# Will this change to a Trainium2 kernel pass its check?

The kernel runs 3 model parts in a row (lintf, moonenc, read2) on the 8 cores of one Trainium2 chip. It is written with Tile and Bass and kept as a source tree under src/, which a build step joins into one file. The check builds it, runs it in the instruction-level simulator with the race detector on, and compares the outputs with a reference. The source before the change passes.

## The change

~~~diff
--- a/src/moonenc/attend.py
+++ b/src/moonenc/attend.py
@@ -3,25 +3,24 @@
 from src.moonenc import config as C
 def heads(K, l):
     pe, act, dve, M, T = K.pe, K.act, K.dve, K.m, K.mm
-    x = M.qkvA
+    x, pe0 = M.qkvA, l * C.PE_B
     pe.wait_ge(T.land_qkv[l], 16)
-    k0, k1, q = (banks.half(K.pairs, n)[:52] for n in (4, 5, 6))
-    for n, out in enumerate((k0, k1)):
-        mm.turn(pe, K.c.ident, [(out[:, i * P : (i + 1) * P], x[:, 3 * n + i, 52:104]) for i in range(3)]).then_inc(T.peB, 1)
-    mm.turn(pe, K.c.ident, [(q[:, i * P : (i + 1) * P], x[:, i, 0:52]) for i in range(6)]).then_inc(T.peB, 1)
-    dve.wait_ge(T.peB, l * C.PE_B + 1)
-    dve.tensor_copy(M.kT[:52, :384], k0[:, :384]).then_inc(T.dvB, 1)
-    act.wait_ge(T.peB, l * C.PE_B + 2)
+    k0, k1, q0, q1 = (banks.half(K.pairs, n)[:52] for n in (4, 5, 7, 6))
+    for out, tiles, cols in ((k0, range(3), slice(52, 104)), (k1, range(3, 6), slice(52, 104)), (q0, range(1), slice(0, 52)), (q1, range(1, 6), slice(0, 52))):
+        pairs = [(out[:, n * P : (n + 1) * P], x[:, i, cols]) for n, i in enumerate(tiles)]
+        mm.turn(pe, K.c.ident, pairs).then_inc(T.peB, 1)
+    act.wait_ge(T.peB, pe0 + 2)
     act.activation(M.kT[:52, 384:], k1[:, :384], AF.Copy).then_inc(T.acB, 1)
-    dve.wait_ge(T.peB, l * C.PE_B + 3)
-    dve.tensor_copy(M.qT[:52], q[:, :768]).then_inc(T.dvB, 1)
+    for n, (dst, src) in enumerate(((M.kT[:52, :384], k0[:, :384]), (M.qT[:52, :P], q0[:, :P]), (M.qT[:52, P:], q1[:, : 5 * P]))):
+        dve.wait_ge(T.peB, pe0 + (1, 3, 4)[n])
+        dve.tensor_copy(dst, src).then_inc(T.dvB, 1)
 def moved(l, i):
     on_act = sum(t <= i for t in C.ON_ACT)
     return l * len(C.ON_ACT) + on_act, l * (6 - len(C.ON_ACT)) + i + 1 - on_act
 def scores(K, l, i):
     pe, M, T = K.pe, K.m, K.mm
-    if i == 0:
-        pe.wait_ge(T.dvB, l * C.DV_B + 2)
+    if i < 2:
+        pe.wait_ge(T.dvB, l * C.DV_B + 2 + i)
         pe.wait_ge(T.acB, l * C.AC_B + 1)
     if i >= 2:
         pe.wait_ge(T.ex, 6 * l + i - 1)
@@ -71,16 +70,15 @@
     dve.wait_ge(T.ex, 6 * l + 6)
     dve.reciprocal(M.rs[:], M.rs[:]).then_inc(T.dvB, 1)
     dve.wait_ge(T.va, 6 * l + 6)
-    dve.wait_ge(T.dvB, l * C.DV_B + 3)
+    dve.wait_ge(T.dvB, l * C.DV_B + 4)
     out = banks.bank(K.pairs, 6)[:, :312].rearrange("p (i e) -> p i e", e=52)
     dve.tensor_tensor(M.mix[:], out, M.rs[:].unsqueeze(2).to_broadcast([P, 6, 52]), OP.mult).then_inc(T.dvB, 1)
-    pool.wait_ge(T.dvB, l * C.DV_B + 4)
+    pool.wait_ge(T.dvB, l * C.DV_B + 5)
     exchange.scatter(pool, M.mixA[:], M.mix[:], T.land_mix[l], getattr(T, f"out_mix{l}"), "R (S r) i e -> S (i r) R e", r=16)
 def run(K, l):
     def spin(count):
         warm.spin(K.pe, K.c.ident, banks.bank(K.pairs, 7), count)
     heads(K, l)
-    spin(1)
     for i in range(2):
         scores(K, l, i)
         row_max(K, l, i)
--- a/src/moonenc/config.py
+++ b/src/moonenc/config.py
@@ -7,6 +7,6 @@
 GAIN, VEC = 32, 32
 ROW = 64
 PE_A, AC_A, DV_A, PO_A = 5, 5, 12, 1
-PE_B, AC_B, DV_B = 3, 1, 4
+PE_B, AC_B, DV_B = 4, 1, 5
 PE_C, AC_C, DV_C, PO_C = 8, 5, 9, 1
 
--- a/src/moonenc/program.py
+++ b/src/moonenc/program.py
@@ -34,21 +34,23 @@
         project.turn_by_position(K, l)
         if l == 0:
             late.window(K, LC.LATE_WINDOWS[1])
+            spin(4, 5)
             late.send(K, 0)
             late.wait_all(K, K.pe, LC.LATE_WINDOWS[1].stop)
         else:
             fill.window(K, WINDOWS[2])
+            spin(4, 2)
             fill.wait_all(K, K.pe, WINDOWS[2].stop)
         attend.run(K, l)
         if l == 0:
             late.window(K, LC.LATE_WINDOWS[2])
-            mlp.merge(K, l, lambda: late.window(K, LC.LATE_WINDOWS[3]))
+            mlp.merge(K, l, lambda: (late.window(K, LC.LATE_WINDOWS[3]), spin(5, 3)))
             late.send(K, 1)
             late.wait_all(K, K.pe, 12)
         else:
             fill.window(K, WINDOWS[3])
             late.total(K, 1)
-            mlp.merge(K, l, lambda: (fill.window(K, WINDOWS[4]), K.pe.wait_ge(K.lm.y, 3)))
+            mlp.merge(K, l, lambda: (fill.window(K, WINDOWS[4]), spin(4, 2), K.pe.wait_ge(K.lm.y, 3)))
             fill.wait_all(K, K.pe, WINDOWS[4].stop)
         mlp.hidden(K, l)
         mlp.second(K, l)
--- a/src/read2/program.py
+++ b/src/read2/program.py
@@ -1,9 +1,11 @@
+from src.common import banks, warm
 from src.read2 import combine, fill, mlp, readout
 from src.read2.config import WINDOWS
 def enter(K):
     K.dve.wait_ge(K.mm.dvC, 18)
     mlp.enter(K)
     fill.window(K, WINDOWS[5])
+    warm.spin(K.pe, K.c.ident, banks.bank(K.pairs, 4), 5)
     mlp.hidden(K)
     mlp.partial(K)
     fill.window(K, WINDOWS[6])
~~~

## Review

The diff splits the query turn in src/moonenc/attend.py into two PSUM halves, numbers 7 and 6, and renumbers PE_B and DV_B. In lines 1 to 80 of that file, which waits on T.dvB, T.peB and T.acB stand there, and which banks do the scores, the row maxima and the mix write or read?

~~~text
$ cat -n src/moonenc/attend.py | sed -n '1,80p'
1	from src.common import banks, exchange, mm, softmax, warm
2	from src.common.names import AF, OP, P
3	from src.moonenc import config as C
4	def heads(K, l):
5	    pe, act, dve, M, T = K.pe, K.act, K.dve, K.m, K.mm
6	    x = M.qkvA
7	    pe.wait_ge(T.land_qkv[l], 16)
8	    k0, k1, q = (banks.half(K.pairs, n)[:52] for n in (4, 5, 6))
9	    for n, out in enumerate((k0, k1)):
10	        mm.turn(pe, K.c.ident, [(out[:, i * P : (i + 1) * P], x[:, 3 * n + i, 52:104]) for i in range(3)]).then_inc(T.peB, 1)
11	    mm.turn(pe, K.c.ident, [(q[:, i * P : (i + 1) * P], x[:, i, 0:52]) for i in range(6)]).then_inc(T.peB, 1)
12	    dve.wait_ge(T.peB, l * C.PE_B + 1)
13	    dve.tensor_copy(M.kT[:52, :384], k0[:, :384]).then_inc(T.dvB, 1)
14	    act.wait_ge(T.peB, l * C.PE_B + 2)
15	    act.activation(M.kT[:52, 384:], k1[:, :384], AF.Copy).then_inc(T.acB, 1)
16	    dve.wait_ge(T.peB, l * C.PE_B + 3)
17	    dve.tensor_copy(M.qT[:52], q[:, :768]).then_inc(T.dvB, 1)
18	def moved(l, i):
19	    on_act = sum(t <= i for t in C.ON_ACT)
20	    return l * len(C.ON_ACT) + on_act, l * (6 - len(C.ON_ACT)) + i + 1 - on_act
21	def scores(K, l, i):
22	    pe, M, T = K.pe, K.m, K.mm
23	    if i == 0:
24	        pe.wait_ge(T.dvB, l * C.DV_B + 2)
25	        pe.wait_ge(T.acB, l * C.AC_B + 1)
26	    if i >= 2:
27	        pe.wait_ge(T.ex, 6 * l + i - 1)
28	    for n in range(2):
29	        out = K.pairs[i % 2][:, n, :384]
30	        last = pe.matmul(out, M.qT[:, i * P : (i + 1) * P], M.kT[:, n * 384 : (n + 1) * 384], start=True, stop=True)
31	    last.then_inc(T.sc, 1)
32	def row_max(K, l, i):
33	    K.dve.wait_ge(K.mm.sc, 6 * l + i + 1)
34	    softmax.minus_max(K.dve, K.m.nm[:, i : i + 1], K.pairs[i % 2][:, :, :384]).then_inc(K.mm.mx, 1)
35	def weights(K, l, i):
36	    act, M, T = K.act, K.m, K.mm
37	    act.wait_ge(T.mx, 6 * l + i + 1)
38	    if i >= 2:
39	        act.wait_ge(T.tn, 6 * l + i - 1)
40	    pr = M.pr[:, i % 2, :].rearrange("p (n k) -> p n k", n=2)
41	    softmax.exps(act, pr, K.pairs[i % 2][:, :, :384], M.nm[:, i : i + 1], M.rs[:, i : i + 1]).then_inc(T.ex, 1)
42	def turned(K, l, i):
43	    pe, T = K.pe, K.mm
44	    pe.wait_ge(T.ex, 6 * l + i + 1)
45	    if i >= 2:
46	        a, d = moved(l, i - 2)
47	        pe.wait_ge(T.eva, a)
48	        pe.wait_ge(T.evd, d)
49	    out = banks.half(K.pairs, 4 + i % 2)
50	    pr = K.m.pr[:, i % 2, :]
51	    mm.turn(pe, K.c.ident, [(out[:, t * P : (t + 1) * P], pr[:, t * P : (t + 1) * P]) for t in range(6)]).then_inc(T.tn, 1)
52	def out_of_psum(K, l, i):
53	    T, src, dst = K.mm, banks.half(K.pairs, 4 + i % 2)[:, :768], K.m.pT[:, i % 2].rearrange("p t q -> p (t q)")
54	    engine = K.act if i in C.ON_ACT else K.dve
55	    engine.wait_ge(T.tn, 6 * l + i + 1)
56	    if i >= 2:
57	        engine.wait_ge(T.va, 6 * l + i - 1)
58	    if i in C.ON_ACT:
59	        K.act.activation(dst, src, AF.Copy).then_inc(T.eva, 1)
60	    else:
61	        K.dve.tensor_copy(dst, src).then_inc(T.evd, 1)
62	def values(K, l, i):
63	    pe, M, T = K.pe, K.m, K.mm
64	    a, d = moved(l, i)
65	    pe.wait_ge(T.eva, a)
66	    pe.wait_ge(T.evd, d)
67	    out = banks.bank(K.pairs, 6)[:, i * 52 : (i + 1) * 52]
68	    mm.chain(pe, out, [(M.pT[:, i % 2, t, :], M.qkvA[:, t, 104:156]) for t in range(6)]).then_inc(T.va, 1)
69	def divided(K, l):
70	    dve, pool, M, T = K.dve, K.pool, K.m, K.mm
71	    dve.wait_ge(T.ex, 6 * l + 6)
72	    dve.reciprocal(M.rs[:], M.rs[:]).then_inc(T.dvB, 1)
73	    dve.wait_ge(T.va, 6 * l + 6)
74	    dve.wait_ge(T.dvB, l * C.DV_B + 3)
75	    out = banks.bank(K.pairs, 6)[:, :312].rearrange("p (i e) -> p i e", e=52)
76	    dve.tensor_tensor(M.mix[:], out, M.rs[:].unsqueeze(2).to_broadcast([P, 6, 52]), OP.mult).then_inc(T.dvB, 1)
77	    pool.wait_ge(T.dvB, l * C.DV_B + 4)
78	    exchange.scatter(pool, M.mixA[:], M.mix[:], T.land_mix[l], getattr(T, f"out_mix{l}"), "R (S r) i e -> S (i r) R e", r=16)
79	def run(K, l):
80	    def spin(count):
~~~

The file shows halves 4, 5, 6 for the turns, banks.half(4 + i % 2) for turned and out_of_psum and banks.bank(6) for the values, and banks.bank(7) for the warm spin in run. The imports on line 1 name src.common.banks. Hazards so far: half 7 against bank 6, halves against bank numbers in spin calls, and dvB and peB counts. Which bytes do half n and bank n name?

~~~text
$ cat -n src/common/banks.py | sed -n '1,20p'
1	from src.common.names import BF, F32, P
2	def place(nc):
3	    return [nc.alloc_psum_tensor(f"pair{k}", [P, 2, 512], F32) for k in range(4)]
4	def bank(pairs, k):
5	    return pairs[k // 2][:, k % 2, :]
6	def half(pairs, k):
7	    return pairs[k // 2][:, k % 2, :].bitcast(BF)
~~~

Both bank(n) and half(n) name PSUM bank n of one pair array, half being a bitcast view, so half 7 lies on the bank that spin in run uses and half 6 lies on the bank of values. From line 79 of src/moonenc/attend.py on: at what places in run does spin or values follow heads, and with which waits between?

~~~text
$ cat -n src/moonenc/attend.py | sed -n '79,120p'
79	def run(K, l):
80	    def spin(count):
81	        warm.spin(K.pe, K.c.ident, banks.bank(K.pairs, 7), count)
82	    heads(K, l)
83	    spin(1)
84	    for i in range(2):
85	        scores(K, l, i)
86	        row_max(K, l, i)
87	    spin(3)
88	    for i in range(C.TILES):
89	        weights(K, l, i)
90	        if i and i - 1 in C.ON_ACT:
91	            out_of_psum(K, l, i - 1)
92	        if i + 2 < C.TILES:
93	            scores(K, l, i + 2)
94	            row_max(K, l, i + 2)
95	        turned(K, l, i)
96	        if i not in C.ON_ACT:
97	            out_of_psum(K, l, i)
98	        if i:
99	            values(K, l, i - 1)
100	    values(K, l, C.TILES - 1)
101	    divided(K, l)
102	    K.act.preload_act_table(AF.Gelu_apprx_tanh)
~~~

Line 87 spins on bank 7 after both scores calls, whose new wait l*DV_B+2 covers the q0 copy and +3 the q1 copy, so that later spin is guarded on the PE. Still open: who held bank 7 and bank 6 before heads, and what banks the new spin(4, 5), spin(4, 2) and spin(5, 3) hit. How does src/moonenc/program.py define spin and what surrounds each hunk?

~~~text
$ cat -n src/moonenc/program.py | sed -n '1,70p'
1	from src.common import banks, warm
2	from src.lintf import config as LC
3	from src.lintf import late
4	from src.moonenc import attend, mlp, normed, project
5	from src.moonenc import config as C
6	from src.read2 import fill
7	from src.read2.config import WINDOWS
8	def prepare(K):
9	    K.pool.memset(K.m.hM[96:, 3, :], 1.0).then_inc(K.mm.vec, 1)
10	    for n, t in enumerate((K.m.qT, K.m.kT)):
11	        K.pool.wait_ge(K.mm.vec, 3 + n)
12	        K.pool.memset(t[:], 0.0).then_inc(K.mm.vec, 1)
13	def run(K):
14	    M, T = K.m, K.mm
15	    def spin(bank, count):
16	        warm.spin(K.pe, K.c.ident, banks.bank(K.pairs, bank), count)
17	    for n, sends in (("ready", 1), ("mix", 1), ("h", 4), ("p", 4)):
18	        K.pool.wait_ge(getattr(K.lm, "out_" + n), 16 * sends)
19	    K.pool.sem_inc(T.vec, 1)
20	    for e in (K.pe, K.act, K.dve):
21	        e.wait_ge(T.vec, 6)
22	    fill.wait_all(K, K.pe, WINDOWS[0].stop)
23	    for l in range(2):
24	        K.dve.wait_ge(K.lm.y if l == 0 else T.dvC, 1 if l == 0 else C.DV_C)
25	        normed.rows(K, M.x0 if l == 0 else M.x[:], T.dvA, T.poA, l * C.PO_A, l * C.DV_A)
26	        if l == 0:
27	            late.window(K, LC.LATE_WINDOWS[0])
28	        else:
29	            fill.window(K, WINDOWS[1])
30	            spin(4, 3)
31	        normed.turned(K, M.hT, C.GAIN + 2 * l, 0, T.peA, T.acA, T.dvA, l * C.PE_A, l * C.AC_A, l * C.DV_A)
32	        spin(4, 2)
33	        project.sums(K, l)
34	        project.turn_by_position(K, l)
35	        if l == 0:
36	            late.window(K, LC.LATE_WINDOWS[1])
37	            late.send(K, 0)
38	            late.wait_all(K, K.pe, LC.LATE_WINDOWS[1].stop)
39	        else:
40	            fill.window(K, WINDOWS[2])
41	            fill.wait_all(K, K.pe, WINDOWS[2].stop)
42	        attend.run(K, l)
43	        if l == 0:
44	            late.window(K, LC.LATE_WINDOWS[2])
45	            mlp.merge(K, l, lambda: late.window(K, LC.LATE_WINDOWS[3]))
46	            late.send(K, 1)
47	            late.wait_all(K, K.pe, 12)
48	        else:
49	            fill.window(K, WINDOWS[3])
50	            late.total(K, 1)
51	            mlp.merge(K, l, lambda: (fill.window(K, WINDOWS[4]), K.pe.wait_ge(K.lm.y, 3)))
52	            fill.wait_all(K, K.pe, WINDOWS[4].stop)
53	        mlp.hidden(K, l)
54	        mlp.second(K, l)
~~~

The file defines spin(bank, count) on the PE alone, and the new spins follow late.window or fill.window on banks 4 and 5, with no wait between. Line 6 imports src.read2.fill, whose window and wait_all surround the hunks of layer 1. Which PSUM banks does a fill window write on the PE, which engine reads them, and what does wait_all make the PE wait for?

~~~text
$ cat -n src/read2/fill.py | sed -n '1,60p'
1	from src.common import banks, gaps, mm
2	from src.common.names import AF, P
3	from src.common.stream import RING
4	from src.read2 import config as C
5	from src.order import N
6	def wait_all(K, engine, units):
7	    gaps.wait_all(engine, K.rm.fd, K.rm.fa, C.FILL, units)
8	def turns(K, units):
9	    pe, R = K.pe, K.r
10	    for u in units:
11	        g, b = (u // 4, u % 4) if u < 24 else (u - 24, 4)
12	        gaps.wait_bank(pe, K.rm.fd, K.rm.fa, C.FILL, u)
13	        load = N[f"r.tab{g}"]
14	        pe.wait_ge(K.ring[load % RING], 16 * (load // RING + 1))
15	        out = banks.half(K.pairs, C.FILL[u][0])
16	        if b < 4:
17	            pairs = [(out[:, t * P : (t + 1) * P], R.tab[:, g * C.TILES + t, b * P : (b + 1) * P]) for t in range(C.TILES)]
18	        else:
19	            pairs = [(out[64 * (t // 4) : 64 * (t // 4) + 64, (t % 4) * P : (t % 4 + 1) * P], R.tab[:, g * C.TILES + t, 512:]) for t in range(C.TILES)]
20	        mm.turn(pe, K.c.ident, pairs).then_inc(K.rm.fp, 1)
21	def out(K, units, engine):
22	    R = K.r
23	    for u in units:
24	        if C.FILL[u][1] != engine:
25	            continue
26	        g, b = (u // 4, u % 4) if u < 24 else (u - 24, 4)
27	        src = banks.half(K.pairs, C.FILL[u][0])
28	        dst, src = (R.tabT[:, C.SLOT[g], b, :], src) if b < 4 else (R.tab4[:, g, :], src[:, :512])
29	        if engine == "dve":
30	            K.dve.wait_ge(K.rm.fp, u + 1)
31	            K.dve.tensor_copy(dst, src).then_inc(K.rm.fd, 1)
32	        else:
33	            K.act.wait_ge(K.rm.fp, u + 1)
34	            K.act.activation(dst, src, AF.Copy).then_inc(K.rm.fa, 1)
35	def window(K, units):
36	    turns(K, units)
37	    out(K, units, "act")
38	    out(K, units, "dve")
~~~

Each fill unit is turned on the PE into half C.FILL[u][0] and copied out by act or dve, C.FILL[u][1]; line 12 waits before reusing a bank. Line 4 takes FILL from src/read2/config.py, and the new spins after fill windows follow WINDOWS[2], WINDOWS[4] and WINDOWS[5]. Which banks do those windows fill, so that a spin on bank 4 may overwrite a unit not yet copied?

~~~text
$ cat -n src/read2/config.py | sed -n '1,40p'
1	D, WIDE, EXTRA, HID, OWN, EPS = 576, 416, 160, 192, 16, 1e-6
2	KB, KP = 6, 96
3	GROUPS, TILES = 6, 8
4	HALF = 288
5	SLOT = (1, 2, 3, 0, 4, 5)
6	_WINDOWS = (
7	    ((5, "act"), (6, "dve"), (5, "act")),
8	    ((5, "act"), (7, "act")), ((5, "act"), (7, "dve"), (6, "dve"), (5, "act"), (7, "dve"), (6, "act")), ((4, "act"),),
9	    ((5, "act"), (7, "act"), (6, "act")),
10	    ((5, "act"), (7, "act"), (6, "act"), (5, "dve"), (7, "dve"), (6, "dve")), ((6, "act"), (7, "dve"), (6, "act"), (7, "dve")),
11	    ((6, "act"), (7, "dve"), (6, "act"), (7, "dve"), (6, "act")),
12	)
13	FILL = sum(_WINDOWS, ())
14	_ENDS = [sum(map(len, _WINDOWS[: n + 1])) for n in range(len(_WINDOWS))]
15	WINDOWS = [range(end - len(w), end) for w, end in zip(_WINDOWS, _ENDS)]
~~~

Line 8 shows that the one unit of WINDOWS[3] sits on bank 4 and is copied by act; WINDOWS[2], [4] and [5] use banks 5, 6 and 7. The hunk at src/moonenc/program.py line 51 spins on bank 4 inside the callable given to mlp.merge after WINDOWS[3]. Does the PE in merge wait for act or for the fill count before that callable, and which banks does merge use?

~~~text
$ cat -n src/moonenc/mlp.py | sed -n '1,60p'
1	from src.common import banks, mm, warm
2	from src.common.names import AF, OP, P
3	from src.common.stream import RING
4	from src.moonenc import config as C
5	from src.moonenc import normed
6	from src.order import N
7	def wait_load(K, name):
8	    n = N["m." + name]
9	    K.pe.wait_ge(K.ring[n % RING], 16 * (n // RING + 1))
10	def merge(K, l, meanwhile):
11	    pe, dve, M, T = K.pe, K.dve, K.m, K.mm
12	    pe0, dv0 = l * C.PE_C, l * C.DV_C
13	    pe.wait_ge(T.land_mix[l], 16)
14	    x = M.mixA[:].rearrange("p s e -> p (s e)").rearrange("p (c b) -> p b c", b=4)
15	    out = banks.half(K.pairs, 0)
16	    mm.turn(pe, K.c.ident, [(out[: C.KP, b * C.OWN : (b + 1) * C.OWN], x[:, b, :]) for b in range(4)]).then_inc(T.peC, 1)
17	    dve.wait_ge(T.peC, pe0 + 1)
18	    dve.tensor_copy(M.mT[:].rearrange("p b t -> p (b t)"), out[: C.KP, : 4 * C.OWN]).then_inc(T.dvC, 1)
19	    wait_load(K, f"wo{l}")
20	    warm.spin(pe, K.c.ident, banks.bank(K.pairs, 6), 1)
21	    pe.wait_ge(T.dvC, dv0 + 1)
22	    acc = banks.bank(K.pairs, 1)[: C.OWN, : C.D]
23	    mm.chain(pe, acc, [(M.mT[:, b, :], M.w["o"][:, b, :]) for b in range(C.KB)]).then_inc(T.peC, 1)
24	    dve.wait_ge(T.peC, pe0 + 2)
25	    dve.tensor_tensor(M.x[:], acc, M.x0 if l == 0 else M.x[:], OP.add).then_inc(T.dvC, 1)
26	    dve.wait_ge(T.dvC, dv0 + 2)
27	    meanwhile()
28	    normed.rows(K, M.x[:], T.dvC, T.poC, l * C.PO_C, dv0 + 2)
29	    normed.turned(K, M.hM, C.GAIN + 2 * l + 1, 1, T.peC, T.acC, T.dvC, pe0 + 2, l * C.AC_C, dv0 + 2)
30	def hidden(K, l):
31	    pe, act, M, T = K.pe, K.act, K.m, K.mm
32	    wait_load(K, f"up{l}")
33	    wait_load(K, f"b_up{l}")
34	    warm.spin(pe, K.c.ident, banks.bank(K.pairs, 6), 1)
35	    pe.wait_ge(T.dvC, l * C.DV_C + 8)
36	    pe.wait_ge(T.acC, l * C.AC_C + 2)
37	    m = 0
38	    for g, count in enumerate(C.UP):
39	        acc = banks.bank(K.pairs, 4 + g)
40	        for n in range(count):
41	            pairs = []
42	            for b in range(C.KB):
43	                k = C.KP + (b == C.KB - 1)
44	                pairs.append((M.up[:k, b, :].rearrange("p (c m) -> p m c", m=C.HB)[:, m + n, :], M.hM[:k, b, :]))
45	            last = mm.chain(pe, acc[:, n * C.OWN : (n + 1) * C.OWN], pairs)
46	        last.then_inc(T.peC, 1)
47	        act.wait_ge(T.peC, l * C.PE_C + 5 + g)
48	        dst = M.hid[:, m : m + count, :].rearrange("p m t -> p (m t)")
49	        act.activation(dst, acc[:, : count * C.OWN], AF.Gelu_apprx_tanh).then_inc(T.acC, 1)
50	        m += count
51	    act.preload_act_table(AF.Exp)
52	def second(K, l):
53	    pe, dve, M, T = K.pe, K.dve, K.m, K.mm
54	    acc = banks.bank(K.pairs, 0)[: C.OWN, : C.D]
55	    row = slice(C.ROW, C.ROW + 1)
56	    wait_load(K, "b_dn")
57	    mm.chain(pe, acc, [(K.c.ones[row, : C.OWN], K.c.rows[row, l * C.D : (l + 1) * C.D])], stop=False)
58	    wait_load(K, f"dn{l}")
59	    m = 0
60	    for g, count in enumerate(C.UP):
~~~

Before its callable, merge makes the PE wait at lines 13, 19 and 21 for land_mix, a ring load and dvC, and there it uses halves and banks 0, 1 and 6; none of those lines waits for act. Fill unit 11 on bank 4 may thus still be in act's copy when spin(4, 2) writes. Does wait_bank, called at line 12 of src/read2/fill.py, count units of other banks too?

~~~text
$ cat -n src/common/gaps.py | sed -n '1,30p'
1	def moved(table, u):
2	    engine = table[u][1]
3	    return engine, sum(e == engine for _, e in table[: u + 1])
4	def wait_out(engine, dve_mark, act_mark, table, u):
5	    by, count = moved(table, u)
6	    engine.wait_ge(dve_mark if by == "dve" else act_mark, count)
7	def wait_all(engine, dve_mark, act_mark, table, units):
8	    for by, mark in (("dve", dve_mark), ("act", act_mark)):
9	        engine.wait_ge(mark, sum(e == by for _, e in table[:units]))
10	def wait_bank(engine, dve_mark, act_mark, table, u):
11	    before = [w for w in range(u) if table[w][0] == table[u][0]]
12	    if before:
13	        wait_out(engine, dve_mark, act_mark, table, before[-1])
~~~

wait_bank waits only for the last earlier unit on the same bank, so units 12, 13 and 14 wait for units 8, 9 and 10, none for unit 11 on bank 4. Between WINDOWS[3] and merge, src/moonenc/program.py line 50 calls late.total. Which waits, banks and windows stand in src/lintf, in total and in the late windows before the spins on banks 4 and 5?

~~~text
$ grep -rnE 'def (window|total|send|wait_all|turns|out|sums|parts)|LATE|late_|gaps\.|K\.pairs|wait_all' src/lintf
src/lintf/norm1.py:10:    psum = banks.half(K.pairs, 3)
src/lintf/norm1.py:39:def turns(K, tiles):
src/lintf/norm1.py:50:            out = banks.half(K.pairs, b)[:, :768].rearrange("p (j i c) -> p j i c", j=2, i=3)
src/lintf/norm1.py:55:    src = banks.half(K.pairs, j // 2)[:, (j % 2) * C.HALF : (j % 2 + 1) * C.HALF]
src/lintf/norm1.py:57:def out_act(K, g, blocks):
src/lintf/norm1.py:64:def out_dve(K, g, blocks):
src/lintf/mix.py:13:                out = banks.bank(K.pairs, b + h)[:, at : at + P]
src/lintf/mix.py:17:    out = banks.half(K.pairs, 4)
src/lintf/mix.py:24:        src = banks.bank(K.pairs, n)[:, : tiles * P].rearrange("p (i t) -> p i t", t=P)
src/lintf/mix.py:31:    act.activation(L.ktok[:].rearrange("p c e -> p (c e)"), banks.half(K.pairs, 4)[:, : 5 * P], AF.Copy).then_inc(M.ac2, 1)
src/lintf/mix.py:36:            out = banks.bank(K.pairs, bank)[:, (s - slots[0]) * 130 : (s - slots[0] + 1) * 130]
src/lintf/mix.py:40:        src = banks.bank(K.pairs, bank)[:, : len(slots) * 130].rearrange("p (s e) -> p s e", e=130)
src/lintf/mix.py:44:def outputs(K, spin):
src/lintf/mix.py:50:            out = banks.bank(K.pairs, 7 if g == 0 else 4)[:, (i % 3) * 130 : (i % 3 + 1) * 130]
src/lintf/mix.py:64:        out = banks.bank(K.pairs, 7 if g == 0 else 4)[:, :390].rearrange("p (i h e) -> p i h e", i=3, h=2)
src/lintf/mix.py:76:        out = banks.half(K.pairs, g)
src/lintf/config.py:6:NEXT, LATE_N = 416, 304
src/lintf/config.py:7:LATE = ((5, "act"), (7, "act"), (6, "act"), (5, "act"), (7, "dve"), (6, "act"), (5, "dve"), (7, "dve"), (4, "act"), (5, "dve"), (7, "act"), (6, "act"))
src/lintf/config.py:8:LATE_WINDOWS = (range(0, 3), range(3, 7), range(7, 10), range(10, 12))
src/lintf/mlp.py:17:        acc = banks.bank(K.pairs, 4 + g % 3)
src/lintf/mlp.py:38:    acc = banks.bank(K.pairs, DOWN[i % 3])[:, : C.NEXT]
src/lintf/mlp.py:46:def send(K, p):
src/lintf/mlp.py:59:    mm.chain(pe, banks.bank(K.pairs, 2)[:96, : C.NEXT], [(c.ones[row, :96], c.rows[row, : C.NEXT])], stop=False)
src/lintf/mlp.py:60:def total(K, p):
src/lintf/mlp.py:66:    m = mm.chain(pe, banks.bank(K.pairs, 2)[:96, : C.NEXT], pairs, start=False, stop=last)
src/lintf/mlp.py:73:    dve.tensor_tensor(L.y[:, : C.NEXT], banks.bank(K.pairs, 2)[:96, : C.NEXT], L.x2[:, : C.NEXT], OP.add).then_inc(M.y, 1)
src/lintf/project.py:14:def sums(K, g):
src/lintf/project.py:16:    q, k, v = (banks.bank(K.pairs, b)[:, : C.HALF] for b in BANKS[g])
src/lintf/project.py:49:        src = banks.bank(K.pairs, BANKS[g][n])[:, : C.HALF]
src/lintf/project.py:59:        src = banks.bank(K.pairs, BANKS[g][n])[:, : C.HALF]
src/lintf/project.py:65:    src = banks.bank(K.pairs, BANKS[g][2])[:, : C.HALF].rearrange("p (i h e) -> p i h e", i=3, h=2)
src/lintf/merge.py:15:        mm.chain(pe, banks.bank(K.pairs, n)[:96, :], pairs, stop=False)
src/lintf/merge.py:20:    up, gains = banks.half(K.pairs, 6)[:, :8], banks.half(K.pairs, 7)[: MC.KP, :16]
src/lintf/merge.py:26:def sums(K):
src/lintf/merge.py:33:        mm.chain(pe, banks.bank(K.pairs, n)[:96, :], [(L.mixA[:, r, :], L.wo[:, r, at]) for r in range(8)], start=False).then_inc(M.pe3, 1)
src/lintf/merge.py:36:    half = [banks.bank(K.pairs, n)[:96, :] for n in range(2)]
src/lintf/merge.py:59:        out = banks.half(K.pairs, 2 + n)
src/lintf/merge.py:64:        src = banks.half(K.pairs, 2 + j // 5)[:, (j % 5) * 96 : (j % 5 + 1) * 96].rearrange("p (i r) -> p i r", r=16)
src/lintf/merge.py:72:        act.activation(L.x2[:, 512 * n : 512 * n + 512], banks.bank(K.pairs, n)[:96, :], AF.Copy).then_inc(M.ac3, 1)
src/lintf/late.py:5:    return slice(C.NEXT + C.LATE_N * n, C.NEXT + C.LATE_N * (n + 1))
(51 lines in all)
~~~

LATE_WINDOWS[2] holds LATE units 7, 8 and 9: bank 7 copied by dve, bank 4 by act and bank 5 by dve; the three bodies in src/lintf/late.py were not in that output. Unit 11 of FILL stays open on bank 4. In late.py, does total make the PE wait on an act count, and do window and send wait or write in the way fill does?

~~~text
$ cat -n src/lintf/late.py | sed -n '1,70p'
1	from src.common import banks, exchange, gaps, mm
2	from src.common.names import AF, OP, P
3	from src.lintf import config as C
4	def columns(n):
5	    return slice(C.NEXT + C.LATE_N * n, C.NEXT + C.LATE_N * (n + 1))
6	def window(K, units):
7	    pe, act, dve, L, M = K.pe, K.act, K.dve, K.l, K.lm
8	    for u in units:
9	        i, at = u // 2, columns(u % 2)
10	        gaps.wait_bank(pe, M.bd, M.ba, C.LATE, u)
11	        acc = banks.bank(K.pairs, C.LATE[u][0])[:, : C.LATE_N]
12	        mm.chain(pe, acc, [(L.hid[:, m, i * P : (i + 1) * P], L.wd[:, m, at]) for m in range(4)]).then_inc(M.bp, 1)
13	        if C.LATE[u][1] == "dve":
14	            dve.wait_ge(M.bp, u + 1)
15	            dve.tensor_copy(L.part[:, i, at], acc).then_inc(M.bd, 1)
16	        else:
17	            act.wait_ge(M.bp, u + 1)
18	            act.activation(L.part[:, i, at], acc, AF.Copy).then_inc(M.ba, 1)
19	def send(K, half):
20	    pool, L, M = K.pool, K.l, K.lm
21	    pool.wait_ge(K.mm.land_qkv0, 16)
22	    gaps.wait_all(pool, M.bd, M.ba, C.LATE, 6 * half + 6)
23	    tiles, at = slice(3 * half, 3 * half + 3), slice(C.NEXT, C.D)
24	    mark = M.land_b1 if half else M.land_b0
25	    exchange.scatter(pool, L.got[:, tiles, at], L.part[:, tiles, at], mark, M.out_b, "R (S r) i c -> S (R r) i c", r=16)
26	def total(K, pair):
27	    pe, dve, L, M, c = K.pe, K.dve, K.l, K.lm, K.c
28	    pe.wait_ge(M.land_b0, 16)
29	    pe.wait_ge(M.land_b1, 16)
30	    row = slice(C.ROW_D, C.ROW_D + 1)
31	    for n in range(2):
32	        at = columns(n)
33	        pairs = [(c.ones[row, :96], c.rows[row, at])] + [(c.pick[:, 80 - 16 * i : 176 - 16 * i], L.got[:, i, at]) for i in range(6)]
34	        acc = banks.bank(K.pairs, 2 * pair + n)[:96, : C.LATE_N]
35	        mm.chain(pe, acc, pairs).then_inc(M.bs, 1)
36	        dve.wait_ge(M.bs, n + 1)
37	        dve.tensor_tensor(L.y[:, at], acc, L.x2[:, at], OP.add).then_inc(M.y, 1)
38	def wait_all(K, engine, units):
39	    gaps.wait_all(engine, K.lm.bd, K.lm.ba, C.LATE, units)
~~~

late.py makes the PE wait in total for land_b0 and land_b1 only, on banks 2 and 3, so it adds no wait for the act copy of FILL unit 11; the bank 5 copy by dve comes ahead of merge's dvC mark. Does any line of src/ besides the fill waits wait on fa, and does spin in src/common/warm.py write the bank or wait?

~~~text
$ grep -rnE '\bf[ad]\b|rm\.f|fill\.wait|def spin|matmul\(|warm.*import|def gate|def ring|RING =|ring\[.*(then_inc|dma)|fill\.C' src
src/schedule.py:65:        fill.wait_all(K, K.pool, len(FILL))
src/common/mm.py:4:        last = pe.matmul(out, lhsT, rhs, start=start and n == 0, stop=stop and n == len(pairs) - 1, skip_group_check=True)
src/common/warm.py:2:def spin(pe, ident, bank, count):
src/common/warm.py:6:        pe.matmul(out, ident[:], rhs, start=True, stop=True)
src/common/stream.py:1:RING = 16
src/common/stream.py:2:def ring(tc):
src/moonenc/attend.py:30:        last = pe.matmul(out, M.qT[:, i * P : (i + 1) * P], M.kT[:, n * 384 : (n + 1) * 384], start=True, stop=True)
src/moonenc/attend.py:80:    def spin(count):
src/moonenc/program.py:15:    def spin(bank, count):
src/moonenc/program.py:22:    fill.wait_all(K, K.pe, WINDOWS[0].stop)
src/moonenc/program.py:41:            fill.wait_all(K, K.pe, WINDOWS[2].stop)
src/moonenc/program.py:52:            fill.wait_all(K, K.pe, WINDOWS[4].stop)
src/read2/readout.py:67:            last = pe.matmul(out[:, n, :], R.pT[:, g % 2, v, :], rhs, start=v == 0, stop=v == C.TILES - 1, skip_group_check=True)
src/read2/plan.py:51:NAMES = ("pe", "ac", "dv", "po", "fp", "fd", "fa", "sc", "mx", "ex", "tn", "ev", "va", "acc", "peC", "acC", "dvC", "sent")
src/read2/fill.py:7:    gaps.wait_all(engine, K.rm.fd, K.rm.fa, C.FILL, units)
src/read2/fill.py:12:        gaps.wait_bank(pe, K.rm.fd, K.rm.fa, C.FILL, u)
src/read2/fill.py:20:        mm.turn(pe, K.c.ident, pairs).then_inc(K.rm.fp, 1)
src/read2/fill.py:30:            K.dve.wait_ge(K.rm.fp, u + 1)
src/read2/fill.py:31:            K.dve.tensor_copy(dst, src).then_inc(K.rm.fd, 1)
src/read2/fill.py:33:            K.act.wait_ge(K.rm.fp, u + 1)
src/read2/fill.py:34:            K.act.activation(dst, src, AF.Copy).then_inc(K.rm.fa, 1)
src/lintf/mix.py:14:                m = pe.matmul(out, L.kT[rows, tok], L.qT[rows, tok], start=True, stop=True, skip_group_check=True)
src/lintf/project.py:31:            pe.matmul(out.rearrange("p (i t) -> p i t", i=3), K.c.rows[row, at_row : at_row + P], ones, start=True, stop=False)
src/lintf/project.py:34:            last = pe.matmul(q, L.wq[:, j, :], L.hT[:, j, at], start=False, stop=stop)
src/lintf/project.py:36:            last = pe.matmul(k, L.wk[:, j, :], L.hT[:, j, at], start=False, stop=stop)
src/lintf/project.py:40:                last = pe.matmul(v[:, i * P : (i + 1) * P], L.hT[:, j, tok], L.wv[:, j, :], start=start and i == 0, stop=stop, skip_group_check=True)
src/lintf/program.py:16:    def spin(bank, count):
~~~

The grep shows fa waited on through fill alone, by pool too in src/schedule.py line 65, and warm.py line 6 writes by pe.matmul. The remaining route to order act before the PE's spin runs through the ring loads that merge and turns wait for. Which waits do src/common/stream.py and its neighbours put before a load, and what columns does spin take?

~~~text
$ grep -rnE '(stream|warm)?.*(wait_ge|dma_start|rhs|out = |gate|after|N\[|LOADS|sem_inc|ring\()' src/common
src/common/mm.py:3:    for n, (lhsT, rhs) in enumerate(pairs):
src/common/mm.py:4:        last = pe.matmul(out, lhsT, rhs, start=start and n == 0, stop=stop and n == len(pairs) - 1, skip_group_check=True)
src/common/warm.py:3:    out = bank.rearrange("p (n c) -> p n c", c=P)
src/common/warm.py:4:    rhs = ident[:].unsqueeze(1).to_broadcast([P, 4, P])
src/common/warm.py:6:        pe.matmul(out, ident[:], rhs, start=True, stop=True)
src/common/stream.py:2:def ring(tc):
src/common/stream.py:8:            queue.wait_ge(getattr(getattr(K, marks), semaphore), count)
src/common/stream.py:12:            queue.wait_ge(K.ring[n % RING], 16 * (n // RING))
src/common/stream.py:13:        queue.dma_start(*loads[name]).then_inc(K.ring[n % RING], 16)
src/common/consts.py:22:        pool.wait_ge(made, 2)
src/common/consts.py:25:        pool.wait_ge(made, 4)
src/common/consts.py:29:        nc.vector.wait_ge(made, 6)
src/common/vectors.py:6:        out = psum[: width // blocks, j * step : j * step + n]
src/common/softmax.py:3:    return dve.tensor_reduce(out, scores, AX.XY, OP.max, negate=True)
src/common/gaps.py:6:    engine.wait_ge(dve_mark if by == "dve" else act_mark, count)
src/common/gaps.py:9:        engine.wait_ge(mark, sum(e == by for _, e in table[:units]))
~~~

The output shows that spin takes the bank as columns of P, with four blocks in rhs, so lines 3 to 6 of warm.py write across the bank, and that stream.py line 8 puts a wait before a load from a table that was not read. The load gates thus stay open. Does the check report a race between spin(4, 2) on the PE and the act copy of FILL unit 11?

## Verdict

1. The change splits the q turn over halves 7 and 6, renumbers PE_B and DV_B, and adds PE spins on banks 4 and 5.
2. q0 on bank 7: wait_all at program.py lines 38 and 41 precedes attend.run. The next spin there, attend.py line 87, follows scores 0 and 1, which wait for dvB +2 and +3. The two q copies come first. Counts 4 and 5 per layer agree with waits 1 to 4 and with dvB 4 and 5.
3. spin(5, 3), layer 0: LATE unit 9 on bank 5 is copied by dve ahead of the merge copy at mlp.py line 18, and the PE waits for that dvC at line 21. Closed.
4. spin(4, 2) in merge, layer 1: WINDOWS[3] is FILL unit 11, bank 4, copied by act (fill.py line 34). Before, wait_all at program.py line 52 ordered that copy ahead of hidden's bank 4.
5. Now the spin stands ahead of line 52. merge waits for land_mix, a load and dvC; late.total for land_b0 and land_b1. Units 12, 13 and 14 wait through gaps.py line 11 for units 8, 9 and 10. The fa count reached at unit 10 is 7 (units 0, 2, 3, 4, 5, 8, 10); unit 11 needs 8. Nothing read orders act's read before the PE's write.
6. Open: load gates at stream.py line 8, and bank 4 before spin(4, 5), before the other spin(4, 2) and in read2's enter. Step 5 weighs most: likely a data race.

Forecast: data race.

## The check

~~~text
tile_stack_lintf_moonenc_read2.py: 41 modules, 1647 lines
E   concourse.bass_interp.WorkerRaceCondition: Worker process crashed during simulation: 1 (exit code 1), 2 (exit code 1), 3 (exit code 1), 4 (exit code 1), 5 (exit code 1), 6 (exit code 1), 7 (exit code 1), 8 (exit code 1)
E   Worker 1 raised bass_rust.PsumBankConflict: PSUM bank conflict (core 0): PE WRITE(pair2) and the earlier Activation READ(pair2) both use PSUM bank 4, partitions 0-31, and nothing orders them: the earlier instruction is Activation instruction #111 and engine PE is only synchronized with Activation instructions through #110. Two engines may not access one 2048-byte PSUM bank within the same 32-partition quadrant at the same time, reads included and whether or not their bytes overlap (here partitions 0-127 on Activation and 0-127 on PE): the bank is one single-ported RAM per partition and the hardware does not arbitrate. On trn2 the NEFF runs to completion and NRT reports TRAINIUM_NC_ERROR_TYPE_PSUM_COLLISION (NRT_EXEC_COMPLETED_WITH_ERR, code 1004), a colliding read can return corrupted data and a colliding Activation or DVE write is mostly dropped; measured for every pairing of a PE write, an Activation read or write and a DVE read or write in one block, clean across quadrants and across banks. Order the two with a semaphore wait, or put them on different banks. (neuron-cc's sched
E   Prior Instruction I-2027 : ACT Activation wait:S[r_fp]>=12 out=[dt.bfloat16@timed_kernel/r_tabT_173_set+15360:[[24576, 128], [1, 1024]]] in=[dt.bfloat16@pair2_set:[[2048, 128], [1, 1024]], 0, 1, 0] func=ActivationFunctionType.Copy  update:S[r_fa]++1 layer=timed_kernel
E   Current Instruction I-2101 :  PE Matmult out=[dt.float32@pair2_set:[[1024, 128], [1, 512]]] in=[dt.bfloat16@timed_kernel/c_ident_94_set:[[128, 128], [0, 4], [1, 128]], dt.bfloat16@timed_kernel/c_ident_94_set:[[128, 128], [1, 128]]] start_tensor_calc=True stop_tensor_calc=True tile_size=(128, 128) tile_position=(0, 0)  layer=timed_kernel
E   Prior READ AP: PhysicalAccessPattern(ap=[[2048, 128], [1, 1024]], offset=0, dtype=dt.bfloat16, dynamic_ap_info=None, memref='pair2', memsetref='pair2_set', shape_register=None, bass_ap=None)
E   Current WRITE AP: PhysicalAccessPattern(ap=[[1024, 128], [1, 512]], offset=0, dtype=dt.float32, dynamic_ap_info=None, memref='pair2', memsetref='pair2_set', shape_register=None, bass_ap=None)
E   Prior Instruction Traceback:
E     File "test_sim_stack_lintf_moonenc_read2.py", line 1161, in test_tile_stack_lintf_moonenc_read2
E       _rtest()
E     File "test_sim_stack_lintf_moonenc_read2.py", line 867, in test_tile_stack_lintf_moonenc_read2
E       _ret = tile_stack_lintf_moonenc_read2_kernel(tc, ins, outs)
E     File "src/main.py:12, in tile_stack_lintf_moonenc_read2_kernel
E       schedule__run(tc, ins, outs)
E     File "src/schedule.py:62, in schedule__run
E       moonenc_program__run(K)
E     File "src/moonenc/program.py:51, in moonenc_program__run
E       read2_fill__window(K, read2_config__WINDOWS[3])
E     File "src/read2/fill.py:37, in read2_fill__window
E       read2_fill__out(K, units, "act")
E     File "src/read2/fill.py:34, in read2_fill__out
E       K.act.activation(dst, src, common_names__AF.Copy).then_inc(K.rm.fa, 1)
E   Current Instruction Traceback:
E     File "test_sim_stack_lintf_moonenc_read2.py", line 1161, in test_tile_stack_lintf_moonenc_read2
E       _rtest()
E     File "test_sim_stack_lintf_moonenc_read2.py", line 867, in test_tile_stack_lintf_moonenc_read2
E       _ret = tile_stack_lintf_moonenc_read2_kernel(tc, ins, outs)
E     File "src/main.py:12, in tile_stack_lintf_moonenc_read2_kernel
E       schedule__run(tc, ins, outs)
E     File "src/schedule.py:62, in schedule__run
E       moonenc_program__run(K)
E     File "src/moonenc/program.py:53, in moonenc_program__run
E       moonenc_mlp__merge(K, l, lambda: (read2_fill__window(K, read2_config__WINDOWS[4]), spin(4, 2), K.pe.wait_ge(K.lm.y, 3)))
E     File "src/moonenc/mlp.py:27, in moonenc_mlp__merge
E       meanwhile()
E     File "src/moonenc/program.py:53, in <lambda>
E       moonenc_mlp__merge(K, l, lambda: (read2_fill__window(K, read2_config__WINDOWS[4]), spin(4, 2), K.pe.wait_ge(K.lm.y, 3)))
E     File "src/moonenc/program.py:16, in spin
E       common_warm__spin(K.pe, K.c.ident, common_banks__bank(K.pairs, bank), count)
E     File "src/common/warm.py:6, in common_warm__spin
E       pe.matmul(out, ident[:], rhs, start=True, stop=True)
E   (The other workers' errors are in this exception's `raised`, and on stderr.)
1 failed
~~~

## Finding the cause

Yes: the message names the PE matmul of spin(4, 2) against the act copy of FILL unit 11, I-2027, on bank 4. The other new spins on bank 4 remained open. From the hunk in src/read2/program.py, where enter spins on bank 4 after mlp.enter: which banks does src/read2/mlp.py use in enter, and what does the PE wait for there?

~~~text
$ cat -n src/read2/mlp.py | sed -n '1,50p'
1	from src.common import banks, exchange, mm, norm
2	from src.common.names import AF, OP
3	from src.common.stream import RING
4	from src.read2 import config as C
5	from src.order import N
6	def wait_load(K, engine, name):
7	    n = N["r." + name]
8	    engine.wait_ge(K.ring[n % RING], 16 * (n // RING + 1))
9	def inverse_rms(K, first, second, dv0, po0, meanwhile=None):
10	    dve, pool, R, T = K.dve, K.pool, K.r, K.rm
11	    mean, var = R.mv[:, 0:1], R.mv[:, 1:2]
12	    norm.moments(dve, R.st[:, 0:1], first, first.shape[-1])
13	    norm.moments(dve, R.st[:, 1:2], second, second.shape[-1]).then_inc(T.dv, 1)
14	    dve.wait_ge(T.dv, dv0 + 1)
15	    dve.bn_aggr(R.mv[:], R.st[:]).then_inc(T.dv, 1)
16	    dve.wait_ge(T.dv, dv0 + 2)
17	    dve.scalar_tensor_tensor(R.ms[:], mean, mean, var, OP.mult, OP.add).then_inc(T.dv, 1)
18	    dve.wait_ge(T.dv, dv0 + 3)
19	    dve.tensor_scalar(R.ms[:], R.ms[:], C.EPS, None, OP.add).then_inc(T.dv, 1)
20	    pool.wait_ge(T.dv, dv0 + 4)
21	    norm.inverse(pool, R.rstd[:], R.ms[:], K.c.half[: C.OWN]).then_inc(T.po, 1)
22	    if meanwhile:
23	        meanwhile()
24	    dve.wait_ge(T.po, po0 + 1)
25	def enter(K):
26	    dve, pool, R, T = K.dve, K.pool, K.r, K.rm
27	    inverse_rms(K, R.y, R.y[:, : C.EXTRA], 0, 0)
28	    wait_load(K, dve, "g_m")
29	    dve.scalar_tensor_tensor(R.h1[:, : C.WIDE], R.y, R.rstd[:], R.gain[:, 0, : C.WIDE], OP.mult, OP.mult)
30	    dve.scalar_tensor_tensor(R.h1[:, C.WIDE :], R.y[:, : C.EXTRA], R.rstd[:], R.gain[:, 0, C.WIDE :], OP.mult, OP.mult).then_inc(T.dv, 1)
31	    pool.wait_ge(T.dv, 5)
32	    exchange.gather(pool, R.h1A[:], R.h1[:], T.land_h1, T.sent, "R r c -> S (R r) c")
33	def hidden(K):
34	    pe, act, dve, R, T = K.pe, K.act, K.dve, K.r, K.rm
35	    x = R.h1A[:].rearrange("p (c b) -> p b c", b=C.KB)
36	    pe.wait_ge(T.land_h1, 16)
37	    turned = [banks.half(K.pairs, n)[: C.KP, :384] for n in range(2)]
38	    for n in range(2):
39	        mm.turn(pe, K.c.ident, [(turned[n][:, b * 128 : (b + 1) * 128], x[:, 3 * n + b, :]) for b in range(3)]).then_inc(T.pe, 1)
40	    dve.wait_ge(T.pe, 1)
41	    dve.tensor_copy(R.hT[:, 0:3, :].rearrange("p b t -> p (b t)"), turned[0]).then_inc(T.dv, 1)
42	    act.wait_ge(T.pe, 2)
43	    act.activation(R.hT[:, 3:6, :].rearrange("p b t -> p (b t)"), turned[1], AF.Copy).then_inc(T.ac, 1)
44	    for n in ("gate", "up"):
45	        wait_load(K, pe, n)
46	    pe.wait_ge(T.dv, 6)
47	    pe.wait_ge(T.ac, 1)
48	    acc = banks.bank(K.pairs, 2)
49	    mm.chain(pe, acc[:, : 2 * C.HID], [(R.hT[:, b, :], R.gu[:, b, :]) for b in range(C.KB)]).then_inc(T.pe, 1)
50	    act.wait_ge(T.pe, 3)
~~~

Alongside src/read2/mlp.py, the earlier occupant of bank 4 before read2's enter is likely hidden at line 39 of src/moonenc/mlp.py, whose tail at line 60 was cut off. Does the PE in second wait for the acC count that act raises after reading bank 4?

~~~text
$ cat -n src/moonenc/mlp.py | sed -n '52,80p'
52	def second(K, l):
53	    pe, dve, M, T = K.pe, K.dve, K.m, K.mm
54	    acc = banks.bank(K.pairs, 0)[: C.OWN, : C.D]
55	    row = slice(C.ROW, C.ROW + 1)
56	    wait_load(K, "b_dn")
57	    mm.chain(pe, acc, [(K.c.ones[row, : C.OWN], K.c.rows[row, l * C.D : (l + 1) * C.D])], stop=False)
58	    wait_load(K, f"dn{l}")
59	    m = 0
60	    for g, count in enumerate(C.UP):
61	        pe.wait_ge(T.acC, l * C.AC_C + 3 + g)
62	        last = mm.chain(pe, acc, [(M.hid[:, m + n, :], M.dn[:, m + n, :]) for n in range(count)], start=False, stop=g == 2)
63	        m += count
64	    last.then_inc(T.peC, 1)
65	    dve.wait_ge(T.peC, l * C.PE_C + 8)
66	    dve.tensor_tensor(M.x[:] if l == 0 else M.y[:], acc, M.x[:], OP.add).then_inc(T.dvC, 1)
~~~

The hunk at src/moonenc/program.py also puts spin(4, 5) and spin(4, 2) after project.turn_by_position and a window on banks 5, 6 and 7. Which banks do sums and turn_by_position use in src/moonenc/project.py, and does an engine still read bank 4 when those spins write it?

~~~text
$ cat -n src/moonenc/project.py | sed -n '1,60p'
1	from src.common import banks, exchange, mm
2	from src.common.names import AF, OP
3	from src.common.stream import RING
4	from src.moonenc import config as C
5	from src.order import N
6	def tables(K):
7	    pool, c, M = K.pool, K.c, K.mm
8	    for n in ("cos", "sin"):
9	        pool.wait_ge(K.ring[N["m." + n] % RING], 16 * (N["m." + n] // RING + 1))
10	    pool.tensor_scalar(c.turn[:, 0], c.turn_raw[:], C.SCALE, None, OP.mult).then_inc(M.vec, 1)
11	    pool.tensor_copy(c.turn[:, 1], c.turn_raw[:]).then_inc(M.vec, 1)
12	def sums(K, l):
13	    pe, M, T = K.pe, K.m, K.mm
14	    pe.wait_ge(T.dvA, l * C.DV_A + 6)
15	    pe.wait_ge(T.acA, l * C.AC_A + 2)
16	    for n, name in enumerate("qkv"):
17	        load = N[f"m.w{name}{l}"]
18	        pe.wait_ge(K.ring[load % RING], 16 * (load // RING + 1))
19	        mm.chain(pe, banks.bank(K.pairs, 2 + n)[: C.OWN, : C.D], [(M.hT[:, b, :], M.w[name][:, b, :]) for b in range(C.KB)]).then_inc(T.peA, 1)
20	def turn_by_position(K, l):
21	    act, dve, pool, M, T = K.act, K.dve, K.pool, K.m, K.mm
22	    pe0, ac0, dv0 = l * C.PE_A, l * C.AC_A, l * C.DV_A
23	    qk = K.pairs[1][: C.OWN, :, : C.D].rearrange("p t (h e) -> p t h e", e=C.E)
24	    for n in range(2):
25	        act.wait_ge(T.peA, pe0 + 3 + n)
26	        act.activation(M.qkv[:, :, n, 32:], qk[:, n, :, 32:], AF.Copy, scale=C.SCALE if n == 0 else 1.0).then_inc(T.acA, 1)
27	    v = banks.bank(K.pairs, 4)[: C.OWN, : C.D].rearrange("p (h e) -> p h e", e=C.E)
28	    act.wait_ge(T.peA, pe0 + 5)
29	    act.activation(M.qkv[:, :, 2, :], v, AF.Copy).then_inc(T.acA, 1)
30	    src = qk[:, :, :, :32].rearrange("p t h (m two) -> p two t h m", two=2)
31	    dst = M.qkv[:, :, 0:2, :32].rearrange("p h t (m two) -> p two t h m", two=2)
32	    cos, sin = (K.c.turn[:, :, n, :].unsqueeze(2).to_broadcast([C.OWN, 2, 8, 16]) for n in range(2))
33	    dve.wait_ge(T.vec, 2)
34	    dve.wait_ge(T.acA, ac0 + 4)
35	    for n, (part, table) in enumerate(((0, cos), (1, sin), (1, cos), (0, sin))):
36	        dve.tensor_tensor(M.tmp[:, n], src[:, part], table, OP.mult).then_inc(T.dvA, 1)
37	    for n, op in enumerate((OP.subtract, OP.add)):
38	        dve.wait_ge(T.dvA, dv0 + 8 + 2 * n)
39	        dve.tensor_tensor(dst[:, n], M.tmp[:, 2 * n], M.tmp[:, 2 * n + 1], op).then_inc(T.dvA, 1)
40	    pool.wait_ge(T.dvA, dv0 + 12)
41	    pool.wait_ge(T.acA, ac0 + 5)
42	    src = M.qkv[:].rearrange("p h t e -> p h (t e)")
43	    exchange.scatter(pool, M.qkvA[:], src, T.land_qkv[l], getattr(T, f"out_qkv{l}"), "R (i r) S c -> S (R r) i c", r=16)
~~~

Act reads v from bank 4 at line 29 of project.py, and the second bank 5 unit in each following window waits for an act copy queued after it; second waits for acC at line 61 before enter's spin, and enter in src/read2/mlp.py touches no bank. Those spins are ordered on the lines read. Does a fill wait ahead of spin(4, 2) in merge make the check pass?

The message names PE matmul I-2101, a write of bank 4 from spin(4, 2) in the merge callable of layer 1, against act's copy I-2027 of FILL unit 11, which waits for r_fp 12. WINDOWS[3] turns that unit into bank 4. The PE goes on through late.total, merge and units 12 to 14, whose bank waits reach units 8, 9 and 10. At unit 10 the fa count is 7 (units 0, 2, 3, 4, 5, 8, 10), while unit 11 raises it to 8. The change put spin(4, 2) ahead of fill.wait_all for WINDOWS[4].stop, which had guarded bank 4 until hidden wrote it. A wait for WINDOWS[3].stop before the spin restores the order and keeps the spin.

~~~diff
--- a/src/moonenc/program.py
+++ b/src/moonenc/program.py
@@ -50,7 +50,7 @@
         else:
             fill.window(K, WINDOWS[3])
             late.total(K, 1)
-            mlp.merge(K, l, lambda: (fill.window(K, WINDOWS[4]), spin(4, 2), K.pe.wait_ge(K.lm.y, 3)))
+            mlp.merge(K, l, lambda: (fill.window(K, WINDOWS[4]), fill.wait_all(K, K.pe, WINDOWS[3].stop), spin(4, 2), K.pe.wait_ge(K.lm.y, 3)))
             fill.wait_all(K, K.pe, WINDOWS[4].stop)
         mlp.hidden(K, l)
         mlp.second(K, l)
~~~

The PE waits for fa 8, which act reaches with the copy of unit 11 after fp 12, so the wait cannot block on later PE work. The bank 4 conflict should go away, and the check likely passes, the other new spins being ordered by the waits read.

~~~text
tile_stack_lintf_moonenc_read2.py: 41 modules, 1647 lines
Relative error of output 0 in the simulator: 3.094e-03
Relative error of output 1 in the simulator: 3.559e-03
Relative error of output 2 in the simulator: 8.994e-03
1 passed
~~~

## Why

In src/moonenc/program.py, layer 1, WINDOWS[3] turns FILL unit 11 into PSUM bank 4, and act copies it out, raising fa to 8. The change placed spin(4, 2), a PE write of bank 4, in the callable given to mlp.merge, ahead of fill.wait_all for WINDOWS[4].stop. The bank waits of units 12 to 14 reach units 8, 9 and 10 and ask for an fa count of 7 at most. The failed run raised PsumBankConflict and named that act read and PE write as unordered; with only a wait for WINDOWS[3].stop added before the spin, the check passed. In these runs, a PE write of bank 4 after unit 11 held where a PE wait counting unit 11's copy stood ahead of it, and failed where the spin preceded that wait.

Read before the verdict: src/moonenc/attend.py:1-80, src/common/banks.py:1-20, src/moonenc/attend.py:79-120, src/moonenc/program.py:1-70, src/read2/fill.py:1-60, src/read2/config.py:1-40, src/moonenc/mlp.py:1-60, src/common/gaps.py:1-30, src/lintf/late.py:1-70.
